# Will this change to a Trainium2 kernel pass its check?

The kernel runs 3 model parts in a row (ast, owsm, falcon3) on the 8 cores of one Trainium2 chip. It is written with Tile and Bass and kept as a source tree under src/, which a build step joins into one file. The check builds it, runs it in the instruction-level simulator with the race detector on, and compares the outputs with a reference. The source before the change passes.

## The change

~~~diff
--- a/src/ast/attend.py
+++ b/src/ast/attend.py
@@ -13,7 +13,7 @@
     for h in range(3):
         b, off, v0 = (0, Q * h, 0) if h < 2 else (1, 0, 64)
         for lo, n in Q_TILES:
-            tiles.append(Tile(a["qt"][:, b, off + lo:off + lo + n], a["kt"][:, b, :], lambda j, v0=v0: a["v"][:, j, v0:v0 + 128], n, h, lo))
+            tiles.append(Tile(a["qt"][:, b, off + lo:off + lo + n], a["kt"][:, b, :], lambda j, v0=v0: a["v"][:, j, v0:v0 + 128], n, h, lo, ready[b]))
     s.free.take(s.dve, of=["send"])
     done = []
     def finish(h, mixed, mark):
@@ -22,7 +22,6 @@
         out = sent(a)[rows, :, h // 2, :]
         done.append(s.dve.step(nc.vector.tensor_scalar(out, mixed[rows, 0:Q].rearrange("p (c t) -> p c t", c=8), project.bias(s, project.VA + h // 2, rows), None, ALU.add)))
         return done[-1]
-    s.pe.wait(*ready)
     Pipeline(s, tiles, finish).run({1: lambda: s.pe.wait(*project.values(s, relayed))})
     arrived, free = s.exchange.scatter(f"scatter_a{l}", got(a), sent(a), "R p s b t -> s p b (R t)", [done[-1]])
     s.free.give("send", free)
--- a/src/ast/config.py
+++ b/src/ast/config.py
@@ -4,5 +4,5 @@
 EXCHANGES = ["gather_a0", "scatter_a0", "gather_a1", "scatter_a1", "y0"]
 TURN_BANKS, OUT_BANKS, UP_BANKS, BIAS_BANK, WARM_BANK = (4, 5), (0, 1), (2, 3, 6, 7), 7, 6
 WARM_NORM, WARM_GATHER, WARM_SCATTER, WARM_FEED = 14, 20, 12, 8
-HOLDS = ["a0up5", "a1up5"]
+HOLDS = [("load", "a0oA"), ("load", "a0down1"), ("used", "a0up5"), ("used", "a1up5")]
 
--- a/src/ast/feed.py
+++ b/src/ast/feed.py
@@ -5,12 +5,13 @@
 from src.common.arena import T
 ACT = mybir.ActivationFunctionType
 TILES = 6
-def run(s, l, after):
+def run(s, l, after, meanwhile):
     nc, a = s.nc, s.a
     for i, b in enumerate(UP_BANKS):
         hidden.open_bank(s, b, f"a{l}b_up", 128 * TILES * i, TILES, s.rows.pick(f"a{l}b_up", T))
     warm.keep(s, TURN_BANKS[0], WARM_FEED)
     ready = norm.feed_forward(s, l, [after])
+    meanwhile()
     rhs, gelu = [a["hmine"][:, k, :] for k in range(KT)], []
     s.free.take(s.act, of=["hidt"])
     for i, b in enumerate(UP_BANKS):
--- a/src/ast/layer.py
+++ b/src/ast/layer.py
@@ -1,11 +1,15 @@
 from src.ast import attend, feed, norm, output, project
-def run(s, l, x, after, meanwhile):
+def run(s, l, x, after, others):
     got = norm.attention(s, l, x, after)
+    s.sp.wait(got)
+    others[0]()
     s.stream.release(got)
-    meanwhile()
     folded, biases = project.prepare(s, l)
     ready = project.keys_and_queries(s, l, got, folded, biases)
     arrived = attend.run(s, l, ready, project.relay(s, got))
+    if l == 0:
+        s.stream.release(arrived)
+    others[1]()
     out = output.run(s, l, arrived)
-    return feed.run(s, l, out)
+    return feed.run(s, l, out, others[2])
 
--- a/src/ast/project.py
+++ b/src/ast/project.py
@@ -8,7 +8,7 @@
 COLUMNS = {QA: ("q", 0), QB: ("q", 128), KA: ("k", 0), KB: ("k", 128), VA: ("v", 0), VB: ("v", 64)}
 PART = {"q": 0, "k": 192, "v": 384}
 def prepare(s, l):
-    w = s.stream.get(f"a{l}qkv", s.pe, s.pool)
+    w = s.stream.get(f"a{l}qkv", s.pe, s.dve)
     norm_bias = [s.cols[0].col16(f"a{l}b_a", k) for k in range(KT)]
     columns = [(f"a{l}b_{n}", lo, [w[:, k, PART[n] + lo:PART[n] + lo + 128] for k in range(KT)], norm_bias) for n, lo in COLUMNS.values()]
     _, biases = fold.bias_columns(s, BIAS_BANK, 0, columns, [s.rows.ready(), s.cols[0].ready])
@@ -20,7 +20,7 @@
     hall = a["hall"][:, :, 0:KT * T].rearrange("p c (k t) -> p c k t", k=KT)
     warm.keep(s, WARM_BANK, WARM_GATHER)
     pe.wait(folded, got)
-    half = bass.ds((s.pid % 2) * HALF, HALF)
+    half = bass.ds((s.core(pe) % 2) * HALF, HALF)
     def chain(bank, lo, rhs):
         s.free.take(pe, of=[bank])
         for k in range(KT):
@@ -35,15 +35,15 @@
         n = (128, 64)[block]
         s.act.wait(keys(kb, lo), biases)
         out = a["kt"][0:n, block, :].rearrange("p (i c) -> p i c", i=2)
-        marks.append(s.act.step(nc.scalar.activation(out, a.bank(kb[0], Q, 2)[0:n], ACT.Identity, bias=bias(s, c, slice(0, n)))))
+        copied = s.act.step(nc.scalar.activation(out, a.bank(kb[0], Q, 2)[0:n], ACT.Identity, bias=bias(s, c, slice(0, n))))
         for b in kb:
-            s.free.give(b, marks[-1])
+            s.free.give(b, copied)
         s.dve.wait(queries(qb, 128 * block), biases)
         for h in range(2 - block):
             rows = slice(64 * h, 64 * h + 64)
             out = a["qt"][rows, block, Q * h:Q * h + Q]
             done = s.dve.step(nc.vector.tensor_scalar(out, a.bank(qb, Q)[rows], bias(s, (QA, QB)[block], rows), 0.125, ALU.add, ALU.mult))
-        marks.append(done)
+        marks.append((copied, done))
         s.free.give(qb, done)
     s.stream.done(f"a{l}qkv", pe.last())
     return marks
--- a/src/common/attention.py
+++ b/src/common/attention.py
@@ -2,8 +2,8 @@
 ALU, ACT, AX = mybir.AluOpType, mybir.ActivationFunctionType, mybir.AxisListType
 SCORES, TURN, MIX = ((0, 1), (2, 3)), (4, 5), (6, 7)
 class Tile:
-    def __init__(self, q, k, v, nq, group, at, bias=None):
-        self.q, self.k, self.v, self.nq, self.group, self.at, self.bias = q, k, v, nq, group, at, bias
+    def __init__(self, q, k, v, nq, group, at, ready, bias=None):
+        self.q, self.k, self.v, self.nq, self.group, self.at, self.ready, self.bias = q, k, v, nq, group, at, ready, bias
 class Pipeline:
     def __init__(self, s, tiles, finish):
         self.s, self.nc, self.tiles, self.finish = s, s.nc, tiles, finish
@@ -16,6 +16,7 @@
         return self.s.a["prob"][0:self.tiles[t].nq, t % 3]
     def scores(self, t):
         s, nc, x = self.s, self.nc, self.tiles[t]
+        s.pe.wait(*x.ready)
         s.free.take(s.pe, of=SCORES[t % 2])
         out = s.a.bank(SCORES[t % 2][0], 320, 2)[0:x.nq]
         for i in range(2):
--- a/src/common/fold.py
+++ b/src/common/fold.py
@@ -15,9 +15,9 @@
     s.free.give(bank, done)
     return used, done
 def gains(s, out, w, columns, after):
-    g = s.pool
-    g.wait(*after)
+    v = s.dve
+    v.wait(*after)
     for k, c in enumerate(columns):
-        mark = g.step(s.nc.gpsimd.tensor_scalar(out[:, k], w[:, k], c, None, ALU.mult))
+        mark = v.step(s.nc.vector.tensor_scalar(out[:, k], w[:, k], c, None, ALU.mult))
     return mark
 
--- a/src/common/setup.py
+++ b/src/common/setup.py
@@ -15,16 +15,16 @@
         s.act.wait(s.dve.step(nc.vector.memset(a["stats"][:, c:c + 1], eps)))
     s.ident = consts.identity(s)
     s.pe.wait(consts.fill(s, s.dve, "zeros"), s.ident)
-    s.cols = [Columns(s, 0, ast_plan.columns(ins))]
-    s.rows = Rows(s, ast_plan.rows(ins, 0) + owsm_plan.rows(ins, 4), consts.fill(s, s.dve, "rows"))
+    s.cols = [Columns(s, s.act, 0, ast_plan.columns(ins))]
+    s.rows = Rows(s, ast_plan.rows(ins, 0) + owsm_plan.rows(ins, 4), consts.fill(s, s.pool, "rows"))
     return x.all()
 def rest(s):
     nc, a, ins = s.nc, s.a, s.ins
     s.act.step(nc.scalar.copy(a["x"][0:T, 0:768], a["y_bf"][0:T, 0:768]))
-    s.cols[0].turn(s.ident)
+    s.cols[0].turn(s.ident, 0)
     s.dve.wait(*[consts.fill(s, s.pool, n) for n in ("qt", "kt", "send")][-1:])
     s.act.wait(s.pool.last())
     s.flip = consts.flip(s)
-    s.cols += [Columns(s, 1, owsm_plan.columns(ins) + owsm_plan.taps(ins)), Columns(s, 2, owsm_plan.merge_taps(ins) + falcon_plan.columns(ins))]
+    s.cols += [Columns(s, s.sp, 1, owsm_plan.columns(ins) + owsm_plan.taps(ins)), Columns(s, s.sp, 2, owsm_plan.merge_taps(ins) + falcon_plan.columns(ins))]
     s.positions = owsm_plan.positions(s)
 
--- a/src/common/state.py
+++ b/src/common/state.py
@@ -7,8 +7,12 @@
         nc = tc.nc
         engines = {"pe": nc.tensor, "act": nc.scalar, "dve": nc.vector, "pool": nc.gpsimd, "sp": nc.sync}
         self.pe, self.act, self.dve, self.pool, self.sp = (Line(tc, e, n) for n, e in engines.items())
-        self.pid = nc.partition_id()
+        self.pid = {}
         self.rows = self.cols = self.stream = self.exchange = None
+    def core(self, line):
+        if line not in self.pid:
+            self.pid[line] = line.eng.partition_id()
+        return self.pid[line]
     def table(self, name):
         self.nc.scalar.preload_act_table_set(name + "_and_others")
 
--- a/src/common/stream.py
+++ b/src/common/stream.py
@@ -6,7 +6,7 @@
         self.name, self.shape, self.parts = name, shape, parts
         self.bytes = arena.size(shape, arena.BF)
 class Stream:
-    def __init__(self, tc, sp, pe, touch, pieces, first, holds):
+    def __init__(self, tc, sp, pe, touch, pieces, holds):
         self.nc, self.sp, self.pe, self.touch, self.pieces = tc.nc, sp, pe, touch, pieces
         self.lanes = [Loads(tc, f"lane{i}") for i in range(LANES)]
         self.index = {p.name: i for i, p in enumerate(pieces)}
@@ -18,10 +18,9 @@
             p.at, at = at, at + p.bytes
             p.need = max((j + 1 for j, q in live if q.at < p.at + p.bytes and p.at < q.at + q.bytes), default=0)
             live = [(j, q) for j, q in live if j >= p.need] + [(i, p)]
-        self.holds = [self.index[first]]
-        for name in holds:
-            used = self.index[name] + 1
-            self.holds.append(next(i for i, p in enumerate(pieces) if p.need > used))
+        for kind, name in holds:
+            i = self.index[name]
+            self.holds.append(i if kind == "load" else next(j for j, p in enumerate(pieces) if p.need > i + 1))
     def run(self):
         while self.next < len(self.pieces) and self.pieces[self.next].need <= len(self.used) and self.next not in self.holds[:1]:
             p, lane = self.pieces[self.next], self.lanes[self.next % LANES]
--- a/src/common/vectors.py
+++ b/src/common/vectors.py
@@ -21,26 +21,26 @@
         one = self.s.a["ident"][:, r:r + 1]
         return one if n == 1 else one.broadcast_to([P, n])
 class Columns:
-    def __init__(self, s, block, table):
+    def __init__(self, s, line, block, table):
         self.s, self.where, self.block, self.loads = s, {}, block, Loads(s.tc, f"cols{block}")
         self.rows = 0
         for names, src in table:
             k = src.shape[0]
             for i, name in enumerate(names):
                 self.where[name] = 128 * block + self.rows + i * (k // len(names))
-            self.loads.start(s.nc.scalar.dma_start(out=s.a["stage"][self.rows:self.rows + k, block, :], in_=src))
+            self.loads.start(line.eng.dma_start(out=s.a["stage"][self.rows:self.rows + k, block, :], in_=src))
             self.rows += k
         assert self.rows <= P
-    def turn(self, ident):
+    def turn(self, ident, bank):
         s, n = self.s, self.rows
-        out = s.a.bank_bf(self.block, P)[:, 0:n]
+        out = s.a.bank_bf(bank, P)[:, 0:n]
         s.pe.wait(ident, self.loads.all())
-        s.free.take(s.pe, of=[self.block])
+        s.free.take(s.pe, of=[bank])
         s.dve.wait(s.pe.step(s.nc.tensor.transpose(out, s.a["stage"][0:n, self.block, :], s.a["ident"][0:n, 0:n])))
         at = slice(128 * self.block, 128 * self.block + n)
         s.dve.step(s.nc.vector.tensor_copy(s.a["cols"][:, at], out))
         self.ready = s.dve.step(s.nc.vector.tensor_copy(s.a["cols16"][:, at], out))
-        s.free.give(self.block, self.ready)
+        s.free.give(bank, self.ready)
     def col(self, name, k):
         at = self.where[name] + k
         return self.s.a["cols"][:, at:at + 1]
--- a/src/falcon3/down.py
+++ b/src/falcon3/down.py
@@ -25,7 +25,7 @@
 def residual(s, y1, got):
     loads = Loads(s.tc, "fres")
     s.sp.wait(got)
-    loads.start(s.nc.sync.dma_start(out=s.a["fres"][0:N], in_=y1[FIRST:FIRST + N, bass.ds((s.pid % 4) * 256, 256)]))
+    loads.start(s.nc.sync.dma_start(out=s.a["fres"][0:N], in_=y1[FIRST:FIRST + N, bass.ds((s.core(s.sp) % 4) * 256, 256)]))
     return loads.all()
 def finish(s, got, res):
     nc, a, ps = s.nc, s.a, s.a.bank(SUM_BANK, 256)[0:N]
--- a/src/owsm/attend.py
+++ b/src/owsm/attend.py
@@ -11,12 +11,11 @@
     for h in range(2):
         for i in range(5):
             window = a["hankel"][:, h, 512 - 128 * i:1152 - 128 * i]
-            tiles.append(Tile(a["qt"][:, h, 128 * i:128 * i + 128], a["kt"][:, 0, :], lambda j: a["v"][:, j, 0:128], 128, 5 * h + i, 0, (a["flip"][:], window)))
+            tiles.append(Tile(a["qt"][:, h, 128 * i:128 * i + 128], a["kt"][:, 0, :], lambda j: a["v"][:, j, 0:128], 128, 5 * h + i, 0, ready, (a["flip"][:], window)))
     def finish(g, mixed, mark):
         rows, t = slice(64 * (g // 5), 64 * (g // 5) + 64), 1 + 128 * (g % 5)
         s.dve.wait(mark)
         return s.dve.step(nc.vector.tensor_scalar(a["mixn"][rows, t:t + 128], mixed[rows, 0:128], a["biases"][rows, project.V:project.V + 1], None, ALU.add))
-    s.pe.wait(*ready)
     Pipeline(s, tiles, finish).run({1: lambda: s.pe.wait(*project.values(s, relayed))} | hooks)
     m = a["mixn"][:]
     windows = bass.AP(tensor=m.tensor, offset=m.offset, ap=[list(m.ap[0]), [T, 8], [1, WIN]])
--- a/src/owsm/config.py
+++ b/src/owsm/config.py
@@ -6,5 +6,5 @@
 CONV_BANKS, LOC_BANKS, ATT_BANKS, MERGE_BANKS = (0, 1), (2, 3), (4, 5), ((6, 7), (0, 1))
 SUM_BANKS, UP_BANKS, WARM_BANK = (2, 3), (0, 1, 6, 7), 4
 WARM_NORM, WARM_MLP = 14, 8
-HOLDS = ["mup3"]
+HOLDS = [("used", "in3"), ("used", "mup3")]
 
--- a/src/owsm/edges.py
+++ b/src/owsm/edges.py
@@ -22,7 +22,7 @@
     nc, a, g = s.nc, s.a, s.pool
     g.wait(got)
     for near, side, u, t in ((0, 1, 0, 0), (2, 0, EDGE + T, WIN - 1)):
-        slot = a["edges"][:, bass.ds(s.pid + near, 1), side, :]
+        slot = a["edges"][:, bass.ds(s.core(g) + near, 1), side, :]
         e = slot[:, 0, 0:FLAG].rearrange("p (k e) -> p k e", k=8)
         g.step(nc.gpsimd.tensor_copy(a["uext"][:, :, u:u + EDGE], e[:, :, 0:EDGE]))
         g.step(nc.gpsimd.tensor_copy(a["aext"][:, :, t:t + 1], e[:, :, EDGE:EDGE + 1]))
--- a/src/owsm/layer.py
+++ b/src/owsm/layer.py
@@ -15,6 +15,7 @@
     s.dve.wait(clean)
     extended = []
     arrived = attend.run(s, [*ready, positions.all()], relayed, {6: lambda: extended.append(edges.extend(s, edges_got))})
+    s.stream.release(arrived)
     y0_home()
     loc = local.run(s, extended[0], taps)
     att = output.run(s, arrived)
--- a/src/owsm/plan.py
+++ b/src/owsm/plan.py
@@ -28,6 +28,6 @@
     loads = Loads(s.tc, "positions")
     for h in range(2):
         src = s.ins["owsm_pos_bias"][h:h + 1, :]
-        loads.start(s.nc.scalar.dma_start(out=s.a["hankel"][:, h, :], in_=bass.AP(tensor=src.tensor, offset=src.offset, ap=[[1, P], [1, 1152]])))
+        loads.start(s.nc.sync.dma_start(out=s.a["hankel"][:, h, :], in_=bass.AP(tensor=src.tensor, offset=src.offset, ap=[[1, P], [1, 1152]])))
     return loads
 
--- a/src/owsm/project.py
+++ b/src/owsm/project.py
@@ -5,15 +5,15 @@
 ALU, ACT = mybir.AluOpType, mybir.ActivationFunctionType
 Q, K, V = range(3)
 def prepare(s):
-    nc, g, w, out = s.nc, s.pool, s.stream.get("oqkv", s.pe, s.pool), s.a["wfold"]
+    nc, v, w, out = s.nc, s.dve, s.stream.get("oqkv", s.pe, s.dve), s.a["wfold"]
     norm_bias = [s.cols[1].col16("b_a", k) for k in range(KT)]
     _, biases = fold.bias_columns(s, BIAS_BANK, 0, [(f"b_{n}", 0, [w[:, i, k, :] for k in range(KT)], norm_bias) for i, n in enumerate("qkv")], [])
     by_tile = w[:].rearrange("p n k f -> p k n f")
     into = out[:, :, 0:384].rearrange("p k (n f) -> p k n f", n=3)
     mark = fold.gains(s, into, by_tile, [s.cols[1].col("g_a", k) for k in range(XT)], [])
     twins = s.a["hallk"][:, 0:KT - XT, 0:384].rearrange("p k (n f) -> p k n f", n=3)
-    g.wait(fold.gains(s, twins, by_tile[:, XT:KT], [s.cols[1].col("g_a", k) for k in range(XT, KT)], []))
-    mark = g.step(nc.gpsimd.tensor_tensor(into[:, 0:KT - XT], into[:, 0:KT - XT], twins, ALU.add))
+    v.wait(fold.gains(s, twins, by_tile[:, XT:KT], [s.cols[1].col("g_a", k) for k in range(XT, KT)], []))
+    mark = v.step(nc.vector.tensor_tensor(into[:, 0:KT - XT], into[:, 0:KT - XT], twins, ALU.add))
     return mark, biases
 def clear(s):
     g = s.pool
--- a/src/owsm/taps.py
+++ b/src/owsm/taps.py
@@ -4,8 +4,8 @@
 PLACES = [("taps", "tap", TAPS, k, j) for k in range(8) for j in range(TAPS)] + [("mtaps", "mtap", MERGE_TAPS, k, j) for k in range(16) for j in range(MERGE_TAPS)]
 def build(s, part, parts):
     n = len(PLACES)
-    s.pool.wait(s.cols[1].ready, s.cols[2].ready)
+    s.dve.wait(s.cols[1].ready, s.cols[2].ready)
     for tile, name, m, k, j in PLACES[n * part // parts:n * (part + 1) // parts]:
-        mark = s.pool.step(s.nc.gpsimd.tensor_scalar(s.a[tile][:, m * k + j, :], s.a["ident"][:], s.cols[1 if name == "tap" else 2].col(f"{name}{j}", k), None, ALU.mult))
+        mark = s.dve.step(s.nc.vector.tensor_scalar(s.a[tile][:, m * k + j, :], s.a["ident"][:], s.cols[1 if name == "tap" else 2].col(f"{name}{j}", k), None, ALU.mult))
     return mark
 
--- a/src/schedule.py
+++ b/src/schedule.py
@@ -29,16 +29,22 @@
     def done(self):
         return self.home, 1, [self.rows[:, :]]
 def layers(s, y0):
-    mark, x, clean = setup.begin(s), s.a["y_bf"][0:T, 0:768], None
+    mark, x = setup.begin(s), s.a["y_bf"][0:T, 0:768]
+    clean, made = [], []
+    def columns():
+        for i, c in enumerate(s.cols[1:]):
+            c.turn(s.ident, ast_config.TURN_BANKS[i])
+        clean.append(edges.clear(s))
+    def diagonals(l):
+        made.append(taps.build(s, l, ast_config.LAYERS))
+    def nothing():
+        pass
     for l in range(ast_config.LAYERS):
-        mark = ast_layer.run(s, l, x, [mark], (lambda: None) if l else (lambda: setup.rest(s)))
-        if l == 0:
-            for c in s.cols[1:]:
-                c.turn(s.ident)
-            clean = edges.clear(s)
-        made, x = taps.build(s, l, 2), s.a["x"][0:T, 0:768]
+        others = [nothing if l else lambda: setup.rest(s), nothing if l else columns, lambda: diagonals(l)]
+        mark = ast_layer.run(s, l, x, [mark], others)
+        x = s.a["x"][0:T, 0:768]
     last = mark
-    return owsm_layer.run(s, mark, made, clean, s.positions, lambda: y0.send(last), y0.arrive)
+    return owsm_layer.run(s, mark, made[-1], clean[0], s.positions, lambda: y0.send(last), y0.arrive)
 def run(tc, ins, outs):
     s = State(tc, ins, outs)
     nc, a = s.nc, s.a
@@ -48,14 +54,14 @@
     with nc.allow_low_precision("bf16 matmul operands"), tc.collective(replica_groups=CORES, shared_outs=shared, sems=2 * len(names)) as handle:
         s.exchange = Exchange(s, handle, names)
         pieces = ast_plan.pieces(ins) + owsm_plan.pieces(ins) + falcon_plan.pieces(ins)
-        s.stream = Stream(tc, s.sp, s.pe, a.touch, pieces, "a0up0", ast_config.HOLDS + owsm_config.HOLDS)
+        s.stream = Stream(tc, s.sp, s.pe, a.touch, pieces, ast_config.HOLDS + owsm_config.HOLDS)
         with section(s, "layers", [y0.done()]):
             mark = layers(s, y0)
         nc.sync.dma_start(out=outs[0][:, :], in_=y0.rows[:, :])
         with section(s, "falcon", [y1.done()]):
             got = falcon_norm.send(s, mark)
             s.stream.release(got)
-            y1.send(mark)
+            y1.send(got)
             res = down.residual(s, y1.rows, y1.got)
             hid = hidden.run(s, falcon_norm.gain(s, got))
             y1.arrive()
~~~

## Review

The diff moves work between engines, adds stream holds and moves waits per tile. How does the stream place pieces, gate loads and interpret its holds?

~~~text
$ cat -n src/common/stream.py | sed -n '1,44p'
1	from src.common import arena
2	from src.common.order import Loads
3	LANES = 4
4	class Piece:
5	    def __init__(self, name, shape, parts):
6	        self.name, self.shape, self.parts = name, shape, parts
7	        self.bytes = arena.size(shape, arena.BF)
8	class Stream:
9	    def __init__(self, tc, sp, pe, touch, pieces, first, holds):
10	        self.nc, self.sp, self.pe, self.touch, self.pieces = tc.nc, sp, pe, touch, pieces
11	        self.lanes = [Loads(tc, f"lane{i}") for i in range(LANES)]
12	        self.index = {p.name: i for i, p in enumerate(pieces)}
13	        self.next, self.used, self.tile, self.landed, self.holds = 0, [], {}, {}, []
14	        at, live = arena.RING, []
15	        for i, p in enumerate(pieces):
16	            if at + p.bytes > arena.END:
17	                at = arena.RING
18	            p.at, at = at, at + p.bytes
19	            p.need = max((j + 1 for j, q in live if q.at < p.at + p.bytes and p.at < q.at + q.bytes), default=0)
20	            live = [(j, q) for j, q in live if j >= p.need] + [(i, p)]
21	        self.holds = [self.index[first]]
22	        for name in holds:
23	            used = self.index[name] + 1
24	            self.holds.append(next(i for i, p in enumerate(pieces) if p.need > used))
25	    def run(self):
26	        while self.next < len(self.pieces) and self.pieces[self.next].need <= len(self.used) and self.next not in self.holds[:1]:
27	            p, lane = self.pieces[self.next], self.lanes[self.next % LANES]
28	            self.sp.wait(lane.all(), *self.used[p.need - 1:p.need] if p.need else ())
29	            t = self.tile[p.name] = self.touch(self.nc.alloc_sbuf_tensor_at("w_" + p.name, p.shape, arena.BF, offset=p.at))
30	            for where, src in p.parts:
31	                lane.start(self.nc.sync.dma_start(out=t[where], in_=src))
32	            self.landed[p.name] = lane.all()
33	            self.next += 1
34	    def release(self, mark):
35	        self.holds.pop(0)
36	        self.sp.wait(mark)
37	        self.run()
38	    def get(self, name, *lines):
39	        for line in lines or (self.pe,):
40	            line.wait(self.landed[name])
41	        return self.touch(self.tile[name])
42	    def done(self, name, mark):
43	        self.used += [mark] * (self.index[name] + 1 - len(self.used))
44	        self.run()
~~~

stream.py showed that used is filled by done and that holds are popped per release. Its line 2 imports from src/common/order.py, which likely defines the engine lines, loads and free marks that the diff calls. How do step, wait, take, give and Loads work?

~~~text
$ cat -n src/common/order.py | sed -n '1,38p'
1	class Line:
2	    def __init__(self, tc, eng, name):
3	        self.eng, self.sem, self.n, self.seen = eng, tc.alloc_semaphore(name), 0, {}
4	    def step(self, inst):
5	        inst.then_inc(self.sem, 1)
6	        self.n += 1
7	        return self, self.n
8	    def last(self):
9	        return self, self.n
10	    def wait(self, *marks):
11	        for by, n in marks:
12	            if n > self.seen.get(by, 0):
13	                self.eng.wait_ge(by.sem, n)
14	                self.seen[by] = n
15	class Loads:
16	    def __init__(self, tc, name):
17	        self.sem, self.n = tc.alloc_semaphore(name), 0
18	    def start(self, dma):
19	        dma.then_inc(self.sem, 16)
20	        self.n += 16
21	    def all(self):
22	        return self, self.n
23	class Arrival:
24	    def __init__(self, handle):
25	        self.handle, self.sem, self.n = handle, handle.sem, 0
26	    def add(self, n):
27	        self.n += n
28	        return self, self.n
29	class Credits:
30	    def __init__(self):
31	        self.users = {}
32	    def take(self, *lines, of):
33	        for name in of:
34	            marks = self.users.pop(name, ())
35	            for line in lines:
36	                line.wait(*marks)
37	    def give(self, name, *marks):
38	        self.users[name] = [*self.users.get(name, ()), *marks]
~~~

order.py showed that Line.wait skips a mark already seen on that line. The diff moves the OWSM twins in hallk to dve. Does the old OWSM project order its relay copy after the twins?

~~~text
$ cat -n src/owsm/project.py | sed -n '1,68p'
1	from concourse import mybir
2	from src.common import fold
3	from src.common.arena import C, T
4	from src.owsm.config import BIAS_BANK, KT, XT
5	ALU, ACT = mybir.AluOpType, mybir.ActivationFunctionType
6	Q, K, V = range(3)
7	def prepare(s):
8	    nc, g, w, out = s.nc, s.pool, s.stream.get("oqkv", s.pe, s.pool), s.a["wfold"]
9	    norm_bias = [s.cols[1].col16("b_a", k) for k in range(KT)]
10	    _, biases = fold.bias_columns(s, BIAS_BANK, 0, [(f"b_{n}", 0, [w[:, i, k, :] for k in range(KT)], norm_bias) for i, n in enumerate("qkv")], [])
11	    by_tile = w[:].rearrange("p n k f -> p k n f")
12	    into = out[:, :, 0:384].rearrange("p k (n f) -> p k n f", n=3)
13	    mark = fold.gains(s, into, by_tile, [s.cols[1].col("g_a", k) for k in range(XT)], [])
14	    twins = s.a["hallk"][:, 0:KT - XT, 0:384].rearrange("p k (n f) -> p k n f", n=3)
15	    g.wait(fold.gains(s, twins, by_tile[:, XT:KT], [s.cols[1].col("g_a", k) for k in range(XT, KT)], []))
16	    mark = g.step(nc.gpsimd.tensor_tensor(into[:, 0:KT - XT], into[:, 0:KT - XT], twins, ALU.add))
17	    return mark, biases
18	def clear(s):
19	    g = s.pool
20	    for h in range(2):
21	        g.wait(g.last())
22	        g.step(s.nc.gpsimd.memset(s.a["qt"][64 - 64 * h:128 - 64 * h, h, :], 0.0))
23	    g.wait(g.last())
24	    return g.last()
25	def keys_and_queries(s, got, folded, biases, cleared):
26	    nc, a, pe, w = s.nc, s.a, s.pe, s.a["wfold"]
27	    hall = a["hall"][:, :, 0:XT * T].rearrange("p c (k t) -> p c k t", k=XT)
28	    pe.wait(folded, got)
29	    done = {}
30	    for n, banks in ((K, (0, 1)), (Q, (2, 3))):
31	        for i, b in enumerate(banks):
32	            s.free.take(pe, of=[b])
33	            for k in range(XT):
34	                mm = nc.tensor.matmul(a.bank(b, 320), w[:, k, 128 * n:128 * n + 128], hall[:, 4 * i:4 * i + 4, k, :], start=k == 0, stop=k == XT - 1)
35	        done[n] = pe.step(mm)
36	    s.stream.done("oqkv", done[Q])
37	    s.act.wait(done[K], biases)
38	    out = a["kt"][:, 0, :].rearrange("p (i c) -> p i c", i=2)
39	    keys = s.act.step(nc.scalar.activation(out, a.bank(0, 320, 2), ACT.Identity, bias=a["biases"][:, K:K + 1]))
40	    s.dve.wait(done[Q], biases, cleared)
41	    for h in range(2):
42	        r = slice(64 * h, 64 * h + 64)
43	        out = a["qt"][r, h, :].rearrange("p (i c) -> p i c", i=2)
44	        queries = s.dve.step(nc.vector.tensor_scalar(out, a.bank(2, 320, 2)[r], a["biases"][r, Q:Q + 1], 0.125, ALU.add, ALU.mult))
45	    for b in range(4):
46	        s.free.give(b, keys if b < 2 else queries)
47	    return keys, queries
48	def relay(s, got):
49	    nc, a = s.nc, s.a
50	    s.pool.wait(got)
51	    for i in range(2):
52	        src = a["hall"][:, 4 * i:4 * i + 4, 0:XT * T].rearrange("p c (k t) -> p k c t", k=XT)
53	        mark = s.pool.step(nc.gpsimd.tensor_copy(a["hallk"][:].rearrange("p k (c t) -> p k c t", c=C)[:, :, 4 * i:4 * i + 4], src))
54	    return mark
55	def values(s, relayed):
56	    nc, a, pe, w = s.nc, s.a, s.pe, s.a["wfold"]
57	    pe.wait(relayed)
58	    marks = []
59	    for b, j0, n in ((6, 0, 4), (7, 4, 1)):
60	        s.free.take(pe, of=[b])
61	        for j in range(n):
62	            t = 128 * (j0 + j)
63	            for k in range(XT):
64	                mm = nc.tensor.matmul(a.bank(b, 512)[:, 128 * j:128 * j + 128], a["hallk"][:, k, t:t + 128], w[:, k, 256:384], start=k == 0, stop=k == XT - 1)
65	        s.act.wait(pe.step(mm))
66	        marks.append(s.act.step(nc.scalar.copy(a["v"][:, j0:j0 + n, 0:128], a.bank(b, 128 * n).rearrange("p (j f) -> p j f", j=n))))
67	        s.free.give(b, marks[-1])
68	    return marks
~~~

OWSM project.py lines 48 to 54 showed relay waiting for got alone before it overwrites hallk, where the changed twins are read and written on dve. In which order does the OWSM layer call these functions?

~~~text
$ cat -n src/owsm/layer.py | sed -n '1,21p'
1	from src.owsm import attend, edges, local, merge, mlp, norm, output, project, unit
2	def run(s, after, taps, clean, positions, y0_send, y0_home):
3	    got, hloc = norm.run(s, after)
4	    s.stream.release(got)
5	    x_ready = norm.residual(s, after)
6	    folded, biases = project.prepare(s)
7	    cleared = project.clear(s)
8	    unit_marks, gate = unit.project(s, hloc)
9	    centred = unit.centre(s, unit_marks)
10	    ready = project.keys_and_queries(s, got, folded, biases, cleared)
11	    relayed = project.relay(s, got)
12	    own = unit.turn(s, centred)
13	    edges_got = edges.gather(s, [*own, gate], clean)
14	    y0_send()
15	    s.dve.wait(clean)
16	    extended = []
17	    arrived = attend.run(s, [*ready, positions.all()], relayed, {6: lambda: extended.append(edges.extend(s, edges_got))})
18	    y0_home()
19	    loc = local.run(s, extended[0], taps)
20	    att = output.run(s, arrived)
21	    return mlp.run(s, merge.run(s, att, loc, x_ready))
~~~

The OWSM layer showed clear and relay on pool after prepare, with only unit.project, unit.centre and keys_and_queries between. Which engine does the exchange issue from, and which marks does it make that engine wait for?

~~~text
$ cat -n src/common/exchange.py | sed -n '1,18p'
1	from src.common.order import Arrival
2	CORES = [list(range(8))]
3	class Exchange:
4	    def __init__(self, s, handle, names):
5	        self.s, self.cc = s, handle
6	        self.got = {n: Arrival(handle.sems[2 * i]) for i, n in enumerate(names)}
7	        self.sent = {n: Arrival(handle.sems[2 * i + 1]) for i, n in enumerate(names)}
8	    def _send(self, name, out, in_, after, how):
9	        nc, got, sent = self.s.nc, self.got[name], self.sent[name]
10	        self.s.pool.wait(*after)
11	        inc = self.cc.remote_dma_broadcast_einops(out, in_, remote_sem=got.handle, local_sem=sent.handle, **how)
12	        return got.add(inc), sent.add(nc.gpsimd.remote_dma_broadcast_local_sem_inc)
13	    def gather(self, name, out, in_, pattern, after):
14	        return self._send(name, out, in_, after, {"repeat": pattern})
15	    def scatter(self, name, out, in_, pattern, after):
16	        return self._send(name, out, in_, after, {"rearrange": pattern})
17	    def settle(self):
18	        self.s.pool.wait(*[(e, e.n) for e in (*self.sent.values(), *self.got.values()) if e.n])
~~~

Do unit.project, unit.centre and unit.turn make pool wait for a dve mark before relay writes hallk?

~~~text
$ cat -n src/owsm/unit.py | sed -n '1,47p'
1	from concourse import mybir
2	from src.common import hidden, norm
3	from src.common.arena import T
4	from src.owsm.config import EDGE, GATE_BANKS, KT, UNIT_BANKS, UNIT_TURN_BANKS
5	ALU, ACT = mybir.AluOpType, mybir.ActivationFunctionType
6	def project(s, hloc):
7	    nc, a = s.nc, s.a
8	    s.pe.wait(*hloc)
9	    unit, gate = [], []
10	    for i, b in enumerate(UNIT_BANKS):
11	        w = s.stream.get(f"in{2 + i}")
12	        s.free.take(s.pe, of=[b])
13	        nc.tensor.matmul(a.bank(b, 512)[0:T], s.rows.pick("b_in", T), s.rows.row("b_in", 1024 + 512 * i, 512), start=True, stop=False)
14	        for k in range(KT):
15	            mm = nc.tensor.matmul(a.bank(b, 512)[0:T], a["hloc"][:, k, :], w[:, k, :], start=False, stop=k == KT - 1)
16	        mark = s.pe.step(mm)
17	        s.stream.done(f"in{2 + i}", mark)
18	        s.act.wait(mark)
19	        unit.append(s.act.step(nc.scalar.activation(a["u32"][0:T, 512 * i:512 * i + 512], a.bank(b, 512)[0:T], ACT.Gelu_apprx_tanh)))
20	        s.free.give(b, unit[-1])
21	    for i, b in enumerate(GATE_BANKS):
22	        w = s.stream.get(f"in{i}")
23	        hidden.open_bank(s, b, "b_in", 512 * i, 4, s.rows.pick("b_in", T))
24	        mark = s.pe.step(hidden.add_tiles(s, b, 4, lambda k, m: w[:, k, 128 * m:128 * m + 128], [a["hloc"][:, k, :] for k in range(KT)]))
25	        s.stream.done(f"in{i}", mark)
26	        s.act.wait(mark)
27	        gate.append(s.act.step(nc.scalar.activation(a["aext"][:, 4 * i:4 * i + 4, 1:T + 1], a.bank(b, 320).rearrange("p (m t) -> p m t", m=4), ACT.Gelu_apprx_tanh)))
28	        s.free.give(b, gate[-1])
29	    s.table("natural_log_exp")
30	    return unit, gate[-1]
31	def centre(s, unit):
32	    u = s.a["u32"][0:T]
33	    root = norm.moments(s, [u[:, 0:512], u[:, 512:1024]], unit)
34	    return norm.centre(s, u, 1024, root)
35	def turn(s, marks):
36	    nc, a, done = s.nc, s.a, [None, None]
37	    for i, (ps, mark) in enumerate(norm.turn(s, UNIT_TURN_BANKS, KT, marks)):
38	        line = (s.dve, s.act)[i]
39	        line.wait(mark)
40	        for k in range(4):
41	            out, g, b = a["uext"][:, 4 * i + k, EDGE:EDGE + T], s.cols[1].col("g_s", 4 * i + k), s.cols[1].col("b_s", 4 * i + k)
42	            if i == 0:
43	                done[i] = s.dve.step(nc.vector.tensor_scalar(out, ps[:, k, :], g, b, ALU.mult, ALU.add))
44	            else:
45	                done[i] = s.act.step(nc.scalar.activation(out, ps[:, k, :], ACT.Identity, bias=b, scale=g))
46	        s.free.give(UNIT_TURN_BANKS[i], done[i])
47	    return done
~~~

The exchange lines 8 to 12 showed pool waiting for the marks in after; the unit lines named no pool wait, leaving the helpers they call, among them norm.moments, norm.centre and norm.turn. Which engines do those functions use, and does pool wait there for dve?

~~~text
$ cat -n src/common/norm.py | sed -n '1,40p'
1	from concourse import mybir
2	from src.common.arena import T
3	ALU, ACT = mybir.AluOpType, mybir.ActivationFunctionType
4	MEAN, VAR, ROOT, EPS, EPS6 = 60, 61, 62, 63, 59
5	def col(s, c, n=1):
6	    return s.a["stats"][0:T, c:c + n]
7	def inverse_root(s, at, eps, after):
8	    nc, act = s.nc, s.act
9	    act.wait(after)
10	    act.wait(act.step(nc.scalar.activation(col(s, at + 1), col(s, at), ACT.Ln, bias=col(s, eps))))
11	    return act.step(nc.scalar.activation(col(s, at + 1), col(s, at + 1), ACT.Exp, scale=-0.5))
12	def moments(s, chunks, after, double_first=False):
13	    nc, v, n = s.nc, s.dve, len(chunks)
14	    v.wait(*after)
15	    for i, c in enumerate(chunks):
16	        mark = v.step(nc.vector.bn_stats(col(s, 6 * i, 6), c))
17	    if double_first:
18	        v.wait(mark)
19	        mark, n = v.step(nc.vector.tensor_copy(col(s, 6 * n, 6), col(s, 0, 6))), n + 1
20	    v.wait(mark)
21	    mark = v.step(nc.vector.bn_aggr(col(s, MEAN, 2), col(s, 0, 6 * n)))
22	    return inverse_root(s, VAR, EPS, mark)
23	def centre(s, x, width, after, parts=2):
24	    nc, v, w = s.nc, s.dve, width // parts
25	    v.wait(after)
26	    s.free.take(v, of=["xhat"])
27	    return [v.step(nc.vector.tensor_scalar(s.a["xhat"][0:T, w * i:w * i + w], x[:, w * i:w * i + w], col(s, MEAN), col(s, ROOT), ALU.subtract, ALU.mult))
28	            for i in range(parts)]
29	def turn(s, banks, tiles, marks):
30	    nc, pe, out, n = s.nc, s.pe, [], tiles // len(banks)
31	    for i, b in enumerate(banks):
32	        pe.wait(marks[i * len(marks) // len(banks)] if len(marks) < len(banks) else marks[(i + 1) * len(marks) // len(banks) - 1])
33	        s.free.take(pe, of=[b])
34	        ps = s.a.bank_bf(b, n * T).rearrange("p (k t) -> p k t", k=n)
35	        for k in range(n):
36	            f = (n * i + k) * 128
37	            mark = pe.step(nc.tensor.transpose(ps[:, k, :], s.a["xhat"][0:T, f:f + 128], s.a["ident"][0:T, 0:T]))
38	        out.append((ps, mark))
39	    s.free.give("xhat", mark)
40	    return out
~~~

common/norm.py showed moments on dve and, through inverse_root, on act, centre on dve and turn on pe, with no pool wait. The hazards are the hallk twins (dve) against relay (pool), turn banks 4 and 5, and early piece loads. Does owsm/norm.py order the hall gather and its got with dve work that follows prepare?

~~~text
$ cat -n src/owsm/norm.py | sed -n '1,39p'
1	from concourse import mybir
2	from src.common import norm, warm
3	from src.common.arena import T
4	from src.owsm.config import KT, TURN_BANKS, WARM_BANK, WARM_NORM, XT
5	ALU, ACT = mybir.AluOpType, mybir.ActivationFunctionType
6	def run(s, after):
7	    nc, a = s.nc, s.a
8	    y = a["y_bf"][0:T]
9	    warm.keep(s, WARM_BANK, WARM_NORM)
10	    root = norm.moments(s, [y[:, 256 * i:256 * i + 256] for i in range(3)], [after], double_first=True)
11	    halves = norm.turn(s, TURN_BANKS, XT, norm.centre(s, y, 128 * XT, root))
12	    s.free.take(s.dve, s.act, of=["xmine"])
13	    copied = []
14	    for i, (ps, mark) in enumerate(halves):
15	        out = a["xmine"][:, 240 * i:240 * i + 240].rearrange("p (k t) -> p k t", t=T)
16	        line, copy = ((s.dve, nc.vector.tensor_copy), (s.act, nc.scalar.copy))[i]
17	        line.wait(mark)
18	        copied.append(line.step(copy(out, ps)))
19	    got, sent = s.exchange.gather("gather_o", a["hall"][:, :, 0:XT * T], a["xmine"][:, 0:XT * T], "R p f -> S p R f", copied)
20	    s.free.give("xmine", sent)
21	    marks = [None, None]
22	    for half, line in ((0, s.dve), (1, s.act)):
23	        line.wait(halves[half][1], copied[0], copied[1])
24	        for k in range(KT):
25	            if k % XT // 3 == half:
26	                src, g, b = halves[half][0][:, k % 3, :], s.cols[1].col("g_g", k), s.cols[1].col("b_g", k)
27	                if half == 0:
28	                    marks[0] = s.dve.step(nc.vector.tensor_scalar(a["hloc"][:, k, :], src, g, b, ALU.mult, ALU.add))
29	                else:
30	                    marks[1] = s.act.step(nc.scalar.activation(a["hloc"][:, k, :], src, ACT.Identity, bias=b, scale=g))
31	    s.table("gelu_apprx_tanh")
32	    for i, b in enumerate(TURN_BANKS):
33	        s.free.give(b, marks[i])
34	    return got, marks
35	def residual(s, after):
36	    nc, a = s.nc, s.a
37	    s.pool.wait(after)
38	    s.pool.step(nc.gpsimd.tensor_copy(a["x"][0:T, 0:768], a["y_bf"][0:T, 0:768]))
39	    return s.pool.step(nc.gpsimd.tensor_copy(a["x"][0:T, 768:1024], a["y_bf"][0:T, 0:256]))
~~~

owsm/norm.py lines 19 to 39 showed no pool wait for anything dve does after residual, so relay still lacks a wait for the dve twins. Does fold.py bias_columns make pool wait?

~~~text
$ cat -n src/common/fold.py | sed -n '1,22p'
1	from concourse import mybir
2	ALU = mybir.AluOpType
3	def bias_columns(s, bank, at, columns, after):
4	    nc, pe, n = s.nc, s.pe, len(columns)
5	    pe.wait(*after)
6	    s.free.take(pe, of=[bank])
7	    ps = s.a.bank(bank, n)
8	    for i, (name, lo, tiles, norm_bias) in enumerate(columns):
9	        nc.tensor.matmul(ps[:, i:i + 1], s.rows.row(name, lo, 128), s.rows.pick(name, 1), start=True, stop=False)
10	        for k, w in enumerate(tiles):
11	            mm = nc.tensor.matmul(ps[:, i:i + 1], w, norm_bias[k], start=False, stop=k == len(tiles) - 1)
12	    used = pe.step(mm)
13	    s.dve.wait(used)
14	    done = s.dve.step(nc.vector.tensor_copy(s.a["biases"][:, at:at + n], ps))
15	    s.free.give(bank, done)
16	    return used, done
17	def gains(s, out, w, columns, after):
18	    g = s.pool
19	    g.wait(*after)
20	    for k, c in enumerate(columns):
21	        mark = g.step(s.nc.gpsimd.tensor_scalar(out[:, k], w[:, k], c, None, ALU.mult))
22	    return mark
~~~

fold.py lines 3 to 16 used pe and dve only. Does attention give banks 4 and 5 back with marks that the new turns can take, and does scores need the removed wait?

~~~text
$ cat -n src/common/attention.py | sed -n '1,74p'
1	from concourse import mybir
2	ALU, ACT, AX = mybir.AluOpType, mybir.ActivationFunctionType, mybir.AxisListType
3	SCORES, TURN, MIX = ((0, 1), (2, 3)), (4, 5), (6, 7)
4	class Tile:
5	    def __init__(self, q, k, v, nq, group, at, bias=None):
6	        self.q, self.k, self.v, self.nq, self.group, self.at, self.bias = q, k, v, nq, group, at, bias
7	class Pipeline:
8	    def __init__(self, s, tiles, finish):
9	        self.s, self.nc, self.tiles, self.finish = s, s.nc, tiles, finish
10	        self.seen, self.exp, self.scaled, self.turned, self.copied, self.mixed = ([None] * len(tiles) for _ in range(6))
11	        self.root = {}
12	    def small(self, t, kind):
13	        n = self.tiles[t].nq
14	        return self.s.a["small"][0:n, 3 * t + kind:3 * t + kind + 1]
15	    def prob(self, t):
16	        return self.s.a["prob"][0:self.tiles[t].nq, t % 3]
17	    def scores(self, t):
18	        s, nc, x = self.s, self.nc, self.tiles[t]
19	        s.free.take(s.pe, of=SCORES[t % 2])
20	        out = s.a.bank(SCORES[t % 2][0], 320, 2)[0:x.nq]
21	        for i in range(2):
22	            cols = slice(320 * i, 320 * i + 320)
23	            mm = nc.tensor.matmul(out[:, i, :], x.q, x.k[:, cols], start=True, stop=x.bias is None)
24	            if x.bias is not None:
25	                mm = nc.tensor.matmul(out[:, i, :], x.bias[0], x.bias[1][:, cols], start=False, stop=True)
26	        mark = s.pe.step(mm)
27	        s.dve.wait(mark)
28	        top = s.dve.step(nc.vector.tensor_reduce(self.small(t, 0), out, AX.XY, ALU.max, negate=True))
29	        s.act.wait(top, *([self.turned[t - 3]] if t >= 3 else []))
30	        self.exp[t] = s.act.step(nc.scalar.activation(self.prob(t).rearrange("q (i r) -> q i r", i=2), out, ACT.Exp, bias=self.small(t, 0), accum_out=self.small(t, 1)))
31	        for b in SCORES[t % 2]:
32	            s.free.give(b, self.exp[t])
33	    def scale(self, t):
34	        s, nc = self.s, self.nc
35	        s.dve.wait(self.exp[t])
36	        s.dve.wait(s.dve.step(nc.vector.reciprocal(self.small(t, 2), self.small(t, 1))))
37	        self.scaled[t] = s.dve.step(nc.vector.tensor_scalar(self.prob(t), self.prob(t), self.small(t, 2), None, ALU.mult))
38	    def turn(self, t):
39	        s, nc, n, b = self.s, self.nc, self.tiles[t].nq, TURN[t % 2]
40	        s.pe.wait(self.scaled[t])
41	        s.free.take(s.pe, of=[b])
42	        out = s.a.bank_bf(b, 640).rearrange("p (j q) -> p j q", j=5)[:, :, 0:n]
43	        for j in range(5):
44	            mm = nc.tensor.transpose(out[:, j, :], self.prob(t)[:, 128 * j:128 * j + 128], s.a["ident"][0:n, 0:n])
45	        self.turned[t] = s.pe.step(mm)
46	        line = s.dve if t % 3 == 2 else s.act
47	        line.wait(self.turned[t], *([self.mixed[t - 3]] if t >= 3 else []))
48	        copy = nc.scalar.copy if line is s.act else nc.vector.tensor_copy
49	        self.copied[t] = line.step(copy(s.a["probt"][:, t % 3, :, 0:n], out))
50	        s.free.give(b, self.copied[t])
51	    def mix(self, t):
52	        s, nc, x = self.s, self.nc, self.tiles[t]
53	        b = MIX[x.group % 2]
54	        if t == 0 or self.tiles[t - 1].group != x.group:
55	            s.free.take(s.pe, of=[b])
56	        s.pe.wait(self.copied[t])
57	        for j in range(5):
58	            mm = nc.tensor.matmul(s.a.bank(b, 512)[:, x.at:x.at + x.nq], x.v(j), s.a["probt"][:, t % 3, j, 0:x.nq], start=j == 0, stop=j == 4)
59	        self.mixed[t] = s.pe.step(mm)
60	        if t + 1 == len(self.tiles) or self.tiles[t + 1].group != x.group:
61	            s.free.give(b, self.finish(x.group, s.a.bank(b, 512), self.mixed[t]))
62	    def run(self, hooks):
63	        n = len(self.tiles)
64	        for t in range(n + 3):
65	            if t < n:
66	                self.scores(t)
67	            if t in hooks:
68	                hooks[t]()
69	            if 0 <= t - 1 < n:
70	                self.scale(t - 1)
71	            if 0 <= t - 2 < n:
72	                self.turn(t - 2)
73	            if 0 <= t - 3 < n:
74	                self.mix(t - 3)
~~~

attention.py lines 41 to 50 take and give the TURN banks (4, 5), so the new column turns meet the last copies, and each scores now waits for the ready marks of its tile. Relay against the twins stays open. In falcon3/norm.py, does send make pool wait for marks that follow the layers mark, so that y1.send(got) still orders the read of y_bf?

~~~text
$ cat -n src/falcon3/norm.py | sed -n '1,37p'
1	from concourse import mybir
2	from src.common import norm
3	from src.common.arena import C, T
4	from src.falcon3.config import FIRST, KT, N, TURN_BANKS, XT
5	ALU, ACT = mybir.AluOpType, mybir.ActivationFunctionType
6	SUM = 56
7	def send(s, after):
8	    nc, a, y = s.nc, s.a, s.a["y_bf"][0:T]
9	    s.act.wait(after)
10	    s.act.wait(s.act.step(nc.scalar.activation(a["u32"][0:T], y, ACT.Square, accum_out=norm.col(s, SUM))))
11	    s.act.wait(s.act.step(nc.scalar.activation(norm.col(s, SUM + 1), norm.col(s, SUM), ACT.Ln, bias=norm.col(s, norm.EPS6), scale=1.0 / 1024)))
12	    root = s.act.step(nc.scalar.activation(norm.col(s, SUM + 1), norm.col(s, SUM + 1), ACT.Exp, scale=-0.5))
13	    s.table("silu")
14	    s.dve.wait(root, after)
15	    s.free.take(s.dve, of=["xhat"])
16	    marks = [s.dve.step(nc.vector.tensor_scalar(a["xhat"][0:T, 512 * i:512 * i + 512], y[:, 512 * i:512 * i + 512], norm.col(s, SUM + 1), None, ALU.mult)) for i in range(2)]
17	    s.free.take(s.dve, of=["xmine"])
18	    (ps, mark), = norm.turn(s, TURN_BANKS[:1], XT, marks)
19	    s.dve.wait(mark)
20	    copied = s.dve.step(nc.vector.tensor_copy(a["xmine"][:].rearrange("p (t k) -> p t k", k=XT), ps.rearrange("p k t -> p t k")))
21	    s.free.give(TURN_BANKS[0], copied)
22	    got, sent = s.exchange.gather("gather_f", a["hall"][:], a["xmine"][:], "R p f -> S p R f", [copied])
23	    s.free.give("xmine", sent)
24	    return got
25	def gain(s, got):
26	    nc, a = s.nc, s.a
27	    tokens = a["hall"][:].rearrange("p c (t k) -> p (c t) k", k=XT)[:, FIRST:FIRST + N, :]
28	    assert FIRST + N == C * T
29	    marks = []
30	    for k in range(KT):
31	        line, out, src, g = (s.act if k % 3 == 2 else s.dve), a["fh"][:, k, :], tokens[:, :, k % XT], s.cols[2].col("fg", k)
32	        line.wait(got)
33	        if line is s.act:
34	            marks.append(line.step(nc.scalar.activation(out, src, ACT.Copy, scale=g)))
35	        else:
36	            marks.append(line.step(nc.vector.tensor_scalar(out, src, g, None, ALU.mult)))
37	    return marks
~~~

falcon3/norm.py lines 14 to 22 make copied follow the layers mark, closing y1.send; relay waits at owsm/project.py line 50 alone. What values do KT and XT give the twins slice?

~~~text
$ cat -n src/owsm/config.py | sed -n '1,9p'
1	D, KT, XT = 1024, 8, 6
2	TAPS, MERGE_TAPS = 5, 3
3	WIN, EDGE = 82, 3
4	EXCHANGES = ["gather_o", "edges", "scatter_o"]
5	TURN_BANKS, UNIT_BANKS, GATE_BANKS, UNIT_TURN_BANKS, BIAS_BANK = (4, 5), (2, 3), (0, 1), (6, 7), 7
6	CONV_BANKS, LOC_BANKS, ATT_BANKS, MERGE_BANKS = (0, 1), (2, 3), (4, 5), ((6, 7), (0, 1))
7	SUM_BANKS, UP_BANKS, WARM_BANK = (2, 3), (0, 1, 6, 7), 4
8	WARM_NORM, WARM_MLP = 14, 8
9	HOLDS = ["mup3"]
~~~

owsm/config.py line 1 gives KT 8 and XT 6, so the twins are hallk tiles 0 and 1, columns 0 to 383. Relay overwrites those bytes on pool behind got alone.

## Verdict

1. The change moves gains and the OWSM fold from pool to dve, splits the ready wait per tile, adds stream holds and moves the column turns.
2. Holds: four become six, and the releases also grow from four to six. The releases wait for marks issued earlier, so a deadlock is unlikely.
3. Banks 4 and 5: attention.py lines 41 and 50 take and give them, and turn takes them. Scores wait on the ready marks of their tile.
4. y1.send(got): falcon3/norm.py lines 14 to 22 put copied, for which pool waits, after the layers mark.
5. Main risk: owsm/project.py lines 14 to 16 write and add the twins in hallk tiles 0 and 1 (KT 8, XT 6). Relay, lines 50 to 53, overwrites hallk on pool. Before, both ran on pool, and the wait in line 15 stood ahead of the add. Now dve writes and reads the twins. Relay waits for got, whose gather (owsm/norm.py line 19) waits for copied, made before the fold. Residual waits for after, and clear for pool itself. PE waits for folded, but pool waits for neither PE nor dve there.
6. Nothing orders relay behind the fold on dve, so the two engines touch hallk unordered: a data race. Not read: ast/norm.py, ast/output.py, owsm/local.py.

Forecast: data race.

## The check

~~~text
tile_stack_ast_owsm_falcon3.py: 43 modules, 1338 lines
E   concourse.bass_interp.WorkerRaceCondition: Worker process crashed during simulation: 1 (exit code 1), 2 (exit code 1), 3 (exit code 1), 4 (exit code 1), 5 (exit code 1)
E   Worker 1 raised bass_rust.RaceCondition: Single-core race (core 0)
E   WRITE(timed_kernel/hallk_113) without proper synchronization with prior op READ(timed_kernel/hallk_113) which is DVE instruction #249, but this WRITE is only synchronized with DVE instructions through #234.
E   Prior Instruction I-2082 : DVE TensorTensor wait:S[dve]>=248 out=[dt.bfloat16@timed_kernel/wfold_114_set:[[3456, 128], [576, 2], [1, 384]]] in=[dt.bfloat16@timed_kernel/wfold_114_set:[[3456, 128], [576, 2], [1, 384]], dt.bfloat16@timed_kernel/hallk_113_set:[[3840, 128], [640, 2], [1, 384]]] op=AluOpType.add  update:S[dve]++1 layer=timed_kernel
E   Current Instruction I-2248 :  PL TensorCopy wait:S[collective_10_88]>=16 out=[dt.bfloat16@timed_kernel/hallk_113_set:[[3840, 128], [640, 6], [1, 320]]] in=[dt.bfloat16@timed_kernel/hall_109_set:[[5120, 128], [80, 6], [640, 4], [1, 80]]]  update:S[pool]++1 layer=timed_kernel
E   Prior READ AP: PhysicalAccessPattern(ap=[[3840, 128], [640, 2], [1, 384]], offset=0, dtype=dt.bfloat16, dynamic_ap_info=None, memref='timed_kernel/hallk_113', memsetref='timed_kernel/hallk_113_set', shape_register=None, bass_ap=None)
E   Current WRITE AP: PhysicalAccessPattern(ap=[[3840, 128], [640, 6], [1, 320]], offset=0, dtype=dt.bfloat16, dynamic_ap_info=None, memref='timed_kernel/hallk_113', memsetref='timed_kernel/hallk_113_set', shape_register=None, bass_ap=None)
E   Shadow view of prior READ:1096
E   Shadow view of current WRITE:165
E   Prior Instruction Traceback:
E     File "test_sim_stack_ast_owsm_falcon3.py", line 1161, in test_tile_stack_ast_owsm_falcon3
E       _rtest()
E     File "test_sim_stack_ast_owsm_falcon3.py", line 867, in test_tile_stack_ast_owsm_falcon3
E       _ret = tile_stack_ast_owsm_falcon3_kernel(tc, ins, outs)
E     File "src/main.py:9, in tile_stack_ast_owsm_falcon3_kernel
E       schedule__run(tc, ins, outs)
E     File "src/schedule.py:59, in schedule__run
E       mark = schedule__layers(s, y0)
E     File "src/schedule.py:47, in schedule__layers
E       return owsm_layer__run(s, mark, made[-1], clean[0], s.positions, lambda: y0.send(last), y0.arrive)
E     File "src/owsm/layer.py:6, in owsm_layer__run
E       folded, biases = owsm_project__prepare(s)
E     File "src/owsm/project.py:16, in owsm_project__prepare
E       mark = v.step(nc.vector.tensor_tensor(into[:, 0:owsm_config__KT - owsm_config__XT], into[:, 0:owsm_config__KT - owsm_config__XT], twins, owsm_project__ALU.add))
E   Current Instruction Traceback:
E     File "test_sim_stack_ast_owsm_falcon3.py", line 1161, in test_tile_stack_ast_owsm_falcon3
E       _rtest()
E     File "test_sim_stack_ast_owsm_falcon3.py", line 867, in test_tile_stack_ast_owsm_falcon3
E       _ret = tile_stack_ast_owsm_falcon3_kernel(tc, ins, outs)
E     File "src/main.py:9, in tile_stack_ast_owsm_falcon3_kernel
E       schedule__run(tc, ins, outs)
E     File "src/schedule.py:59, in schedule__run
E       mark = schedule__layers(s, y0)
E     File "src/schedule.py:47, in schedule__layers
E       return owsm_layer__run(s, mark, made[-1], clean[0], s.positions, lambda: y0.send(last), y0.arrive)
E     File "src/owsm/layer.py:11, in owsm_layer__run
E       relayed = owsm_project__relay(s, got)
E     File "src/owsm/project.py:53, in owsm_project__relay
E       mark = s.pool.step(nc.gpsimd.tensor_copy(a["hallk"][:].rearrange("p k (c t) -> p k c t", c=common_arena__C)[:, :, 4 * i:4 * i + 4], src))
E   caused by RuntimeError: in instruction I-2248: OpDebugInfo(OpDebugInfoData { op_name: None, tensorizer_id: None, filename: Some("tile_stack_ast_owsm_falcon3.py"), lineno: Some(962), bass_funcname: Some("owsm_project__relay"), kernel_name: Some("test_tile_stack_ast_owsm_falcon3:timed_kernel"), 
E   (The other workers' errors are in this exception's `raised`, and on stderr.)
1 failed
~~~

## Finding the cause

The check answered that the pair is a race: the pool copy at project.py line 53 writes hallk while the dve add at line 16 reads it. Does a pool wait for the folded mark in relay cure the reported pair, and does the check then report anything else?

The message names DVE instruction 249, the TensorTensor of src/owsm/project.py line 16, which reads the twins in hallk, and the pool TensorCopy of relay, line 53, which overwrites hallk while it is ordered behind DVE only through instruction 234. The change moved prepare and fold.gains from pool to dve. Before, the twins, their add and relay were all instructions of pool, issued in that order, and pool's wait for its own last mark in clear (line 21), between the add and relay, put the copy after the add. Now relay waits on pool for the arrival got alone, and got covers the gather sent in owsm/norm.py before prepare was issued. PE waits for folded in keys_and_queries, yet pool waits there for neither PE nor dve. The edit of line 16 from gpsimd to vector, without a new wait in relay, set it off.

~~~diff
--- a/src/owsm/layer.py
+++ b/src/owsm/layer.py
@@ -8,7 +8,7 @@
     unit_marks, gate = unit.project(s, hloc)
     centred = unit.centre(s, unit_marks)
     ready = project.keys_and_queries(s, got, folded, biases, cleared)
-    relayed = project.relay(s, got)
+    relayed = project.relay(s, got, folded)
     own = unit.turn(s, centred)
     edges_got = edges.gather(s, [*own, gate], clean)
     y0_send()
--- a/src/owsm/project.py
+++ b/src/owsm/project.py
@@ -45,9 +45,9 @@
     for b in range(4):
         s.free.give(b, keys if b < 2 else queries)
     return keys, queries
-def relay(s, got):
+def relay(s, got, folded):
     nc, a = s.nc, s.a
-    s.pool.wait(got)
+    s.pool.wait(got, folded)
     for i in range(2):
         src = a["hall"][:, 4 * i:4 * i + 4, 0:XT * T].rearrange("p c (k t) -> p k c t", k=XT)
         mark = s.pool.step(nc.gpsimd.tensor_copy(a["hallk"][:].rearrange("p k (c t) -> p k c t", c=C)[:, :, 4 * i:4 * i + 4], src))
~~~

The race on hallk should be gone, because pool waits for the mark of the add, which is the last dve instruction of the fold, before its first copy. The kernel likely passes, since dve does not wait there for a later pool instruction; a second unordered pair elsewhere remains possible.

~~~text
tile_stack_ast_owsm_falcon3.py: 43 modules, 1338 lines
Relative error of output 0 in the simulator: 3.905e-03
Relative error of output 1 in the simulator: 4.941e-03
Relative error of output 2 in the simulator: 5.732e-03
1 passed
~~~

The fix was run again with one part left out at a time (lines of the changed kernel):
- src/owsm/layer.py:11: needed; without it: E   TypeError: owsm_project__relay() missing 1 required positional argument: 'folded'
- src/owsm/project.py:48: needed; without it: E   TypeError: owsm_project__relay() takes 2 positional arguments but 3 were given
- src/owsm/project.py:50: needed; without it: E   concourse.bass_interp.WorkerRaceCondition: Worker process crashed during simulation: 5 (exit code 1)

## Why

The change moves prepare's twins in hallk, and the add that reads them at src/owsm/project.py line 16, from pool to dve, while relay still overwrites hallk on pool at line 53. Relay waited for got alone, whose gather owsm/norm.py issues before prepare. The check raised RaceCondition on core 0: the pool write was ordered behind DVE only through instruction 234, and the add is 249. With folded, the add's mark, in relay's wait at line 50, the kernel passed; without that line, a WorkerRaceCondition returned, though its printed line names no tile.

In these runs, relay's overwrite of hallk held with the add ahead of it on pool, or with the add on dve and pool waiting for folded, and failed with the add on dve and relay waiting for got alone.

Read before the verdict: src/common/stream.py:1-44, src/common/order.py:1-38, src/owsm/project.py:1-68, src/owsm/layer.py:1-21, src/common/exchange.py:1-18, src/owsm/unit.py:1-47, src/common/norm.py:1-40, src/owsm/norm.py:1-39, src/common/fold.py:1-22, src/common/attention.py:1-74, src/falcon3/norm.py:1-37, src/owsm/config.py:1-9.
